# Will this change to a Trainium2 kernel pass its check?

The kernel runs 3 model parts in a row (w2v, aftf, olmo1) on the 8 cores of one Trainium2 chip. It is written with Tile and Bass and kept as a source tree under src/, which a build step joins into one file. The check builds it, runs it in the instruction-level simulator with the race detector on, and compares the outputs with a reference. The source before the change passes.

## The change

~~~diff
--- a/src/aftf/mix.py
+++ b/src/aftf/mix.py
@@ -10,13 +10,13 @@
     for k in range(8):
         step = nc.tensor.matmul(ps, lhsT=a[w][:, k, :], rhs=x[:, k], start=k == 0 and bias_row is None, stop=k == 7)
     return ps, s.pe.tick(step)
-def flip(K, s, bank, src, dst, ready):
-    nc, ps = K.nc, K.A.half(bank)
+def flip(K, s, ps, src, dst, ready):
+    nc = K.nc
     s.pe.wait(ready)
     for r in range(4):
         step = nc.tensor.transpose(ps[:, 128 * r : 128 * r + 128], src[:, 128 * r : 128 * r + 128], K.A["ident"][:, :])
     s.dve.wait(s.pe.tick(step))
-    return s.dve.tick(nc.vector.tensor_copy(dst[:, :, :], ps[:, 0:512].rearrange("p (r f) -> p r f", r=4)))
+    return s.dve.tick(nc.vector.tensor_copy(dst[:, :, :], ps.rearrange("p (r f) -> p r f", r=4)))
 def weigh(K, s, bank, src, ready):
     nc = K.nc
     s.pe.wait(ready)
@@ -37,15 +37,15 @@
         v, full = project(K, s, 1, "wv2")
         s.dve.wait(full, heavy)
         both = s.dve.tick(nc.vector.scalar_tensor_tensor(out=hvT[:, :], in0=v, scalar=vec[:, BV : BV + 1], in1=heT[:, :], op0=ALU.add, op1=ALU.mult))
-        he = flip(K, s, 4, heT, heN, heavy)
+        he = flip(K, s, a.half(3)[:, 0:512], heT, heN, heavy)
         q, full = project(K, s, 2, "wq2")
         s.act.wait(full)
         gate = s.act.tick(nc.scalar.activation(out=sig[:, :], in_=q, func=ACTF.Sigmoid, bias=vec[:, BQ : BQ + 1], scale=1.0))
-        hv = flip(K, s, 5, hvT, hvN, both)
-        s.dve.wait(weigh(K, s, 6, heN, he))
-        part = s.dve.tick(nc.vector.reciprocal(rden[:, :], a.bank(6)))
-        s.dve.wait(weigh(K, s, 7, hvN, hv), part)
-        part = s.dve.tick(nc.vector.tensor_tensor(out=rden[:, :], in0=rden[:, :], in1=a.bank(7), op=ALU.mult))
+        hv = flip(K, s, a.half(3)[:, 512:1024], hvT, hvN, both)
+        s.dve.wait(weigh(K, s, 4, heN, he))
+        part = s.dve.tick(nc.vector.reciprocal(rden[:, :], a.bank(4)))
+        s.dve.wait(weigh(K, s, 5, hvN, hv), part)
+        part = s.dve.tick(nc.vector.tensor_tensor(out=rden[:, :], in0=rden[:, :], in1=a.bank(5), op=ALU.mult))
         s.dve.wait(part, gate)
         dst = a["mix2_s"][:, :, :].rearrange("p s (h i) -> p h s i", h=2)
         for h in range(2):
@@ -53,6 +53,6 @@
             step = nc.vector.tensor_tensor(out=dst[:, h], in0=two(rden), in1=two(sig), op=ALU.mult)
         s.dve.tick(step)
         s.last(s.pe, a["x1_d"], a["wk2"], a["wv2"], a["wq2"], a["bkrow"], a["ones"], a["ident"], a["nearT"])
-        s.last(s.dve, heT, hvT, sig, heN, hvN, rden, a["mix2_s"], vec, m, *a.pair)
+        s.last(s.dve, heT, hvT, sig, heN, hvN, rden, a["mix2_s"], vec, m, *a.pair[0:3])
         s.last(s.act, heT, sig, vec, m, a.pair[1])
 
--- a/src/aftf/near.py
+++ b/src/aftf/near.py
@@ -13,7 +13,7 @@
             s.pool.wait(ready)
             masked.append(s.pool.tick(nc.gpsimd.affine_select(out=diag, in_=diag, pattern=[[-1, 128]], compare_op=ALU.is_ge, fill=0.0, base=0, channel_multiplier=1)))
         for r in range(4):
-            ps = a.half(6 + r % 2)
+            ps = a.half(4 + r % 2)
             s.pe.wait(*masked, *emptied[r - 2 : r - 1])
             for t in range(r, 4):
                 step = nc.tensor.transpose(ps[:, 128 * t : 128 * t + 128], pos[:, t, 128 * r : 128 * r + 128], a["ident"][:, :])
@@ -21,5 +21,5 @@
             emptied.append(s.dve.tick(nc.vector.tensor_copy(nearT[:, r, 128 * r : 512], ps[:, 128 * r : 512])))
         s.last(s.pe, pos, a["ident"])
         s.last(s.act, m)
-        s.last(s.dve, nearT, a.pair[3])
+        s.last(s.dve, nearT, a.pair[2])
 
--- a/src/common/mlp.py
+++ b/src/common/mlp.py
@@ -3,41 +3,56 @@
 def chunks(T):
     n = 8 if 8 * T <= 512 else 4
     return [(r, n) for r in range(0, 8, n)]
-def up(K, p, tiles=range(4)):
-    nc, a = K.nc, K.A
-    h, w, hid, T = a[p.hd], a[p.wup], a[p.hid], p.T
-    steps = [(j, r0, nr) for j in tiles for r0, nr in chunks(T)]
-    used = a.pair[0 : (min(len(steps), 4) + 1) // 2]
-    with section(K, "up_" + p.hid) as s:
-        gelus = []
-        for i, (j, r0, nr) in enumerate(steps):
-            ps = a.bank(i % 4)[:, 0 : nr * T]
-            s.pe.wait(*gelus[i - 4 : i - 3])
+class Banks:
+    def __init__(self, K, s):
+        self.K, self.s, self.i, self.emptied = K, s, 0, []
+    def take(self, n):
+        self.s.pe.wait(*self.emptied[-2:-1] if self.i > 1 else ())
+        self.i += 1
+        return self.K.A.bank(6 + (self.i - 1) % 2)[:, 0:n]
+    def give(self, mark):
+        self.emptied.append(mark)
+        return mark
+def up(K, s, p, banks, tiles):
+    nc, a, T = K.nc, K.A, p.T
+    h, w, hid = a[p.hd], a[p.wup], a[p.hid]
+    for j in tiles:
+        for r0, nr in chunks(T):
+            ps = banks.take(nr * T)
             for k in range(8):
                 cols = h[:, r0 : r0 + nr, T * k : T * k + T]
                 mm = nc.tensor.matmul(ps, lhsT=w[:, k, 128 * j : 128 * j + 128], rhs=cols, start=k == 0, stop=k == 7)
             s.act.wait(s.pe.tick(mm))
-            b = a[p.vec][:, p.bup + j : p.bup + j + 1]
-            gelus.append(s.act.tick(nc.scalar.activation(out=hid[:, j, r0 * T : r0 * T + nr * T], in_=ps, func=ACTF.Gelu_apprx_tanh, bias=b)))
-        s.last(s.pe, h, w)
-        s.last(s.act, hid, a[p.vec], *used)
-def down(K, p, tiles=range(8)):
-    nc, a = K.nc, K.A
-    w, hid, out, T = a[p.wdn], a[p.hid], a[p.ps], p.T
-    steps = [(j, r0, nr) for j in tiles for r0, nr in chunks(T)]
-    used = a.pair[2 : 2 + (min(len(steps), 4) + 1) // 2]
-    with section(K, "down_" + p.hid) as s:
-        emptied = []
-        for i, (j, r0, nr) in enumerate(steps):
-            ps = a.bank(4 + i % 4)[:, 0 : nr * T]
-            s.pe.wait(*emptied[i - 4 : i - 3])
+            b, out = a[p.vec][:, p.bup + j : p.bup + j + 1], hid[:, j, r0 * T : r0 * T + nr * T]
+            banks.give(s.act.tick(nc.scalar.activation(out=out, in_=ps, func=ACTF.Gelu_apprx_tanh, bias=b)))
+            yield
+def down(K, s, p, banks, tiles):
+    nc, a, T = K.nc, K.A, p.T
+    w, hid, out = a[p.wdn], a[p.hid], a[p.ps]
+    s.pe.wait(*banks.emptied[-1:])
+    for j in tiles:
+        for r0, nr in chunks(T):
+            ps = banks.take(nr * T)
             for k in range(4):
                 mm = nc.tensor.matmul(ps, lhsT=w[:, k, 128 * j : 128 * j + 128], rhs=hid[:, k, r0 * T : r0 * T + nr * T], start=k == 0, stop=k == 3)
-            e, copy = ((s.dve, nc.vector.tensor_copy), (s.act, nc.scalar.copy))[i % 2]
+            e, copy = ((s.dve, nc.vector.tensor_copy), (s.act, nc.scalar.copy))[banks.i % 2]
             e.wait(s.pe.tick(mm))
-            dst, src = out[:, r0 : r0 + nr, T * j : T * j + T], ps.rearrange("p (s t) -> p s t", t=T)
-            emptied.append(e.tick(copy(dst, src)))
-        s.last(s.pe, w, hid)
-        for e in (s.dve, s.act):
-            s.last(e, out, *used)
+            banks.give(e.tick(copy(out[:, r0 : r0 + nr, T * j : T * j + T], ps.rearrange("p (s t) -> p s t", t=T))))
+            yield
+def run(K, p, ups=(), downs=(), beside=None, loads=()):
+    a = K.A
+    with section(K, f"mlp_{p.hid}_{len(ups)}{len(downs)}") as s:
+        banks, other = Banks(K, s), beside and beside(K, s)
+        for n, steps in ((2, up(K, s, p, banks, ups)), (1, down(K, s, p, banks, downs))):
+            for i, _ in enumerate(steps):
+                if banks.i == 1:
+                    K.stream.put(K, s, loads, (s.pe, 1))
+                for _ in range(n if other else 0):
+                    other.step()
+        if other:
+            other.close()
+        s.last(s.pe, *([a[p.hd], a[p.wup]] if ups else []), *([a[p.wdn]] if downs else []), a[p.hid])
+        s.last(s.act, a[p.hid], *([a[p.vec]] if ups else []), a.pair[3], *([a[p.ps]] if downs else []))
+        if downs:
+            s.last(s.dve, a[p.ps], a.pair[3])
 
--- a/src/common/section.py
+++ b/src/common/section.py
@@ -16,7 +16,8 @@
                 self.engine.wait_ge(clock.sem, n)
 class Section:
     def __init__(self, nc, sems, done):
-        self.done, self.at_end = done, []
+        self.done, self.at_end, self.loads = done, [], {}
+        self.sp = Clock(nc.sync, None)
         self.clocks = [Clock(getattr(nc, e), s) for e, s in zip(ENGINES, sems)]
         self.pe, self.act, self.dve, self.pool = self.clocks
     def free(self, mark, *tensors):
--- a/src/common/stream.py
+++ b/src/common/stream.py
@@ -1,20 +1,23 @@
-from src.common.section import whole
+from src.common.section import section, whole
 RING = 4
 class Stream:
     def __init__(self, tc):
         self.ring = [tc.alloc_semaphore(f"load{i}") for i in range(RING)]
         self.turn = 0
+    def put(self, K, s, loads, *marks):
+        s.sp.wait(*marks)
+        for tensor, dst, src in loads:
+            sem = self.ring[self.turn % RING]
+            n = s.loads.get(sem.num, 0)
+            if self.turn >= RING:
+                K.nc.sync.wait_ge(sem, n)
+            s.loads[sem.num] = n + 16
+            K.nc.sync.dma_start(out=dst, in_=src).then_inc(sem, 16)
+            s.done.setdefault((sem, n + 16), []).append(whole(tensor))
+            self.turn += 1
     def issue(self, K, name, loads):
-        done, count = {}, [0] * RING
-        with K.tc.tile_critical(name="load_" + name, done=done):
-            for tensor, dst, src in loads:
-                i = self.turn % RING
-                if self.turn >= RING:
-                    K.nc.sync.wait_ge(self.ring[i], count[i])
-                count[i] += 16
-                K.nc.sync.dma_start(out=dst, in_=src).then_inc(self.ring[i], 16)
-                done.setdefault((self.ring[i], count[i]), []).append(whole(tensor))
-                self.turn += 1
+        with section(K, "load_" + name) as s:
+            self.put(K, s, loads)
 def folded(K, name, src, k=8):
     t = K.A[name]
     return t, whole(t), K.ins[src][:, :].rearrange("(p k) n -> p k n", k=k)
--- a/src/olmo1/plan.py
+++ b/src/olmo1/plan.py
@@ -3,8 +3,8 @@
 GATE_AT = (0, 46, 86, 70)
 DOWN_AT = (26, 34, 181, 143)
 PLAN = {
-    **{f"gate{i}": (GATE_AT[i] * KB, (128, 2, 8, 256), BF16, (6, 6, 12, 13)[i], 16) for i in range(4)},
-    **{f"upw{i}": (GATE_AT[i] * KB + 8 * KB, (128, 2, 8, 256), BF16, (6, 6, 12, 13)[i], 16) for i in range(4)},
+    **{f"gate{i}": (GATE_AT[i] * KB, (128, 2, 8, 256), BF16, (8, 9, 12, 13)[i], 16) for i in range(4)},
+    **{f"upw{i}": (GATE_AT[i] * KB + 8 * KB, (128, 2, 8, 256), BF16, (8, 9, 12, 13)[i], 16) for i in range(4)},
     **{f"dn{i}": (DOWN_AT[i] * KB, (128, 8, 2, 256), BF16, (15, 15, 14, 14)[i], 17) for i in range(4)},
     "z3_s": (67 * KB, (128, 16, 32), BF16, 15, 16),
     "z3_d": (135 * KB, (128, 8, 512), BF16, 15, 16),
--- a/src/schedule.py
+++ b/src/schedule.py
@@ -26,58 +26,52 @@
     load_(K, "first", load.first(K))
     load.vectors(K)
     consts.make(K)
-    load_(K, "second", load.second(K) + aftf_load.early(K))
-    load.biases(K)
-    aftf_load.vectors(K)
-    olmo1_load.vectors(K)
     with exchange.round_of(K, 8, "h0_d0", "h0_d1", "mixA_d", "mixB_d", "hA_d", "hB_d", "pA_d", "x1_d"):
+        w2v_enter.run(K, 0)
+        load.cast(K)
         for b in range(2):
-            w2v_enter.run(K, b)
             project.columns(K, w2v_enter.COLUMNS[b])
-            exchange.gather(K, a[f"h0_d{b}"][:, :, :], a[f"h0_s{b}"][:, :, :].rearrange("p k t -> p (k t)"))
+            gather_rows(K, f"h0_d{b}", f"h0_s{b}")
+            if b == 0:
+                w2v_enter.run(K, 1)
+        qkv.run(K, 0)
+        qkv.run(K, 1, load.second(K) + aftf_load.early(K))
+        load.biases(K)
         load.residual(K)
-        qkv.run(K, 0)
-        qkv.run(K, 1)
         attend.run(K, w2v.A, (0, 1))
-        exchange.scatter(K, a["mixA_d"][:, :, :], a["mixA_s"][:, :, :])
-        attend.run(K, w2v.B, (0,))
+        scatter(K, "mixA_d", "mixA_s")
+        aftf_load.vectors(K)
+        olmo1_load.vectors(K)
         aftf_load.biases(K)
         project.run(K, A)
         project.columns(K, A)
-        exchange.gather(K, a["hA_d"][:, :, :], a["hA_s"][:, :, :].rearrange("p k t -> p (k t)"))
-        attend.run(K, w2v.B, (1,))
-        exchange.scatter(K, a["mixB_d"][:, :, :], a["mixB_s"][:, :, :])
-        mlp.up(K, A)
-        load_(K, "olmo1_0", olmo1_load.gate_up(K, 0) + olmo1_load.gate_up(K, 1))
-        mlp.down(K, A)
-        exchange.scatter(K, a["pA_d"][:, :, :], a["pA_s"][:, :, :])
+        gather_rows(K, "hA_d", "hA_s")
+        mlp.run(K, A, range(4), range(8), beside=lambda K, s: attend.Attend(K, s, w2v.B, (0, 1)))
+        scatter(K, "pA_d", "pA_s")
+        scatter(K, "mixB_d", "mixB_s")
+        near.run(K)
         project.run(K, B)
+        finish.run(K, A)
+        load_(K, "aftf_late", aftf_load.late(K) + olmo1_load.gate_up(K, 0))
+        enter.run(K, a["yA"])
         project.columns(K, B)
-        exchange.gather(K, a["hB_d"][:, :, :], a["hB_s"][:, :, :].rearrange("p k t -> p (k t)"))
-        near.run(K)
-        load_(K, "aftf_late", aftf_load.late(K))
-        finish.run(K, A)
-        enter.run(K, a["yA"])
-        mlp.up(K, B, (0, 1))
+        gather_rows(K, "hB_d", "hB_s")
         project.columns(K, aftf_groups.ENTER)
-        exchange.gather(K, a["x1_d"][:, :, :], a["x1_s"][:, :, :].rearrange("p k t -> p (k t)"))
-    mlp.up(K, B, (2, 3))
+        gather_rows(K, "x1_d", "x1_s")
+    mlp.run(K, B, range(4), loads=olmo1_load.gate_up(K, 1))
     with exchange.round_of(K, 5, "y0_root", "mix2_d", "h2_d", "p2_d", "pB_d"):
+        mix.run(K)
+        scatter(K, "mix2_d", "mix2_s")
         stores.send_stripes(K, a["y0_root"], w2v.A.stripes, a["yA"])
-        mlp.down(K, B, (0, 1))
-        mix.run(K)
-        exchange.scatter(K, a["mix2_d"][:, :, :], a["mix2_s"][:, :, :])
-        mlp.down(K, B, (2, 3, 4))
+        mlp.run(K, B, downs=(0, 1, 2, 3, 4))
         project.run(K, C)
-        mlp.down(K, B, (5, 6))
+        mlp.run(K, B, downs=(5, 6))
         project.columns(K, C)
-        exchange.gather(K, a["h2_d"][:, :, :], a["h2_s"][:, :, :].rearrange("p k t -> p (k t)"))
-        mlp.down(K, B, (7,))
-        exchange.scatter(K, a["pB_d"][:, :, :], a["pB_s"][:, :, :])
-        load_(K, "olmo1_2", olmo1_load.gate_up(K, 2) + olmo1_load.gate_up(K, 3))
-        mlp.up(K, C)
-        mlp.down(K, C)
-        exchange.scatter(K, a["p2_d"][:, :, :], a["p2_s"][:, :, :])
+        gather_rows(K, "h2_d", "h2_s")
+        mlp.run(K, B, downs=(7,))
+        scatter(K, "pB_d", "pB_s")
+        mlp.run(K, C, range(4), range(8), loads=olmo1_load.gate_up(K, 2) + olmo1_load.gate_up(K, 3))
+        scatter(K, "p2_d", "p2_s")
     with exchange.round_of(K, 3, "y0_root", "y1_root", "z3_d"):
         finish.run(K, B)
         load_(K, "olmo1_4", olmo1_load.down(K, 0) + olmo1_load.down(K, 1) + olmo1_load.down(K, 2) + olmo1_load.down(K, 3))
@@ -89,7 +83,7 @@
         stores.send_stripes(K, a["y1_root"], ((0, 1), (256, 1)), a["y2"])
     down.selector(K)
     with exchange.round_of(K, 6, "res3", "hid3_d0", "hid3_d1", "hid3_d2", "hid3_d3", "y2_root"):
-        exchange.scatter(K, a["res3"][:, :, :], a["y2c"][:, :, :])
+        scatter(K, "res3", "y2c")
         for q in range(4):
             gateup.quarter(K, q)
             exchange.gather(K, a[f"hid3_d{q}"][:, :, :], a[f"hid3_s{q}"][:, :, :].rearrange("p j t -> p (j t)"))
@@ -98,4 +92,8 @@
         down.run(K)
         stores.send_columns(K, a["y2_root"], a["y3"])
     stores.store(K, 2, a["y2_root"])
+def gather_rows(K, dst, src):
+    exchange.gather(K, K.A[dst][:, :, :], K.A[src][:, :, :].rearrange("p k t -> p (k t)"))
+def scatter(K, dst, src):
+    exchange.scatter(K, K.A[dst][:, :, :], K.A[src][:, :, :])
 
--- a/src/w2v/attend.py
+++ b/src/w2v/attend.py
@@ -10,25 +10,32 @@
         stop = min(end, (q // 256 + 1) * 256)
         yield q - g.spans[b][0], q // 256, q % 256 // 32, (stop - q) // 32
         q = stop
-def run(K, g, blocks):
-    a, todo = K.A, [u for b in blocks for u in units(g, b)]
-    n = len(todo)
-    ends = {sum(u[0] <= b for u in todo): b for b in blocks}
-    with section(K, f"attend{g.name}{blocks[0]}") as s:
-        exps, scaled, flipped, copied = [], [], [], []
-        for i in range(n + 5):
-            if i < n:
-                exps.append(weigh(K, s, g, todo[i], i, exps[i - 2 : i - 1], flipped[i - 4 : i - 3]))
-            if 0 <= i - 1 < n:
-                scaled.append(scale(K, s, i - 1, exps[i - 1]))
-            if 0 <= i - 3 < n:
-                flipped.append(flip(K, s, i - 3, scaled[i - 3], copied[i - 5 : i - 4]))
-            if 0 <= i - 4 < n:
-                copied.append(copy(K, s, todo[i - 4], i - 4, flipped[i - 4]))
-            if i - 4 in ends:
-                mix(K, s, g, ends[i - 4], copied[i - 6 : i - 4])
+class Attend:
+    def __init__(self, K, s, g, blocks):
+        self.K, self.s, self.g, self.blocks, self.i = K, s, g, blocks, 0
+        self.todo = [u for b in blocks for u in units(g, b)]
+        self.ends = {sum(u[0] <= b for u in self.todo): b for b in blocks}
+        self.exps, self.scaled, self.flipped, self.copied, self.mixed = [], [], [], [], []
+    def step(self):
+        K, s, g, i, n, copied = self.K, self.s, self.g, self.i, len(self.todo), self.copied
+        if i < n:
+            self.exps.append(weigh(K, s, g, self.todo[i], i, self.exps[i - 2 : i - 1], self.flipped[i - 4 : i - 3]))
+        if 0 <= i - 1 < n:
+            self.scaled.append(scale(K, s, i - 1, self.exps[i - 1]))
+        if 0 <= i - 3 < n:
+            self.flipped.append(flip(K, s, i - 3, self.scaled[i - 3], copied[i - 4 : i - 3]))
+        if 0 <= i - 4 < n:
+            copied.append(copy(K, s, self.todo[i - 4], i - 4, self.flipped[i - 4]))
+        if i - 4 in self.ends:
+            self.mixed.append(mix(K, s, g, self.ends[i - 4], copied[i - 6 : i - 4], self.mixed[-1:]))
+        self.i += 1
+        return self.i < n + 5
+    def close(self):
+        while self.step():
+            pass
+        s, g, a, blocks = self.s, self.g, self.K.A, self.blocks
         s.last(s.pe, a["q" + g.name], a["kT"], a["v"], a["ident"], *(a[f"p{i}"] for i in range(4)), *(a[f"pT{2 * b + e}"] for b in blocks for e in range(2)))
-        s.last(s.dve, a[f"mix{g.name}_s"], a["att1"], a.pair[2], a.pair[3])
+        s.last(s.dve, a[f"mix{g.name}_s"], a["att1"], a.pair[2])
         s.last(s.act, a.pair[0], a.pair[1], a.pair[2])
 def weigh(K, s, g, unit, i, pair_free, p_free):
     nc, a = K.nc, K.A
@@ -52,7 +59,7 @@
     s.dve.wait(s.dve.tick(nc.vector.reciprocal(st[:, 2:3], st[:, 1:2])))
     return s.dve.tick(nc.vector.tensor_scalar(out=p[:, :], in0=p[:, :], scalar1=st[:, 2:3], scalar2=None, op0=ALU.mult))
 def flip(K, s, i, ready, bank_free):
-    nc, p, ps = K.nc, K.A[f"p{i % 4}"], K.A.half(4 + i % 2)
+    nc, p, ps = K.nc, K.A[f"p{i % 4}"], K.A.half(4)
     s.pe.wait(ready, *bank_free)
     for r in range(5):
         step = nc.tensor.transpose(ps[:, 128 * r : 128 * r + 128], p[:, 128 * r : 128 * r + 128], K.A["ident"][:, :])
@@ -60,17 +67,17 @@
 def copy(K, s, unit, i, ready):
     nc, a = K.nc, K.A
     b, e, _, c = unit
-    cols = a.half(4 + i % 2)[:, 0:640].rearrange("p (r t) -> p r t", r=5)
+    cols = a.half(4)[:, 0:640].rearrange("p (r t) -> p r t", r=5)
     clock, put = (s.dve, nc.vector.tensor_copy) if i % 4 == 3 else (s.act, nc.scalar.copy)
     clock.wait(ready)
     if e is None:
         put(a[f"pT{2 * b}"][:, :, c : c + 64], cols[:, :, 0:64])
         return clock.tick(put(a[f"pT{2 * b + 1}"][:, :, c : c + 64], cols[:, :, 64:128]))
     return clock.tick(put(a[f"pT{2 * b + e}"][:, :, c : c + 128], cols))
-def mix(K, s, g, b, ready):
+def mix(K, s, g, b, ready, bank_free):
     nc, a, n = K.nc, K.A, g.spans[b][1]
-    out = a.pair[3][:, b, 0:n]
-    s.pe.wait(*ready)
+    out = a.bank(5)[:, 0:n]
+    s.pe.wait(*ready, *bank_free)
     for r in range(5):
         for e in range(2):
             rows = slice(64 * e, 64 * e + 64)
@@ -80,5 +87,8 @@
         dst = a[f"mix{g.name}_s"][:, s0 : s0 + ns, 32 * h : 32 * h + 32]
         src = out[:, c : c + 32 * ns].rearrange("p (s i) -> p s i", i=32)
         step = nc.vector.tensor_copy(dst, src)
-    s.dve.tick(step)
+    return s.dve.tick(step)
+def run(K, g, blocks):
+    with section(K, f"attend{g.name}{blocks[0]}") as s:
+        Attend(K, s, g, blocks).close()
 
--- a/src/w2v/groups.py
+++ b/src/w2v/groups.py
@@ -7,5 +7,5 @@
         T=g.mine, mix=f"mix{n}_d", w="wo1", x="x" + n, z="zg", h=f"h{n}_s", scratch="stg1", row="AB".index(n), vec="vec1", gain=GM, bias=BM, eps=EPS,
         after="bd1", bank=bank, hd=f"h{n}_d", wup="wup1", hid="hid" + n, bup=BUP, wdn="wdn1", ps=f"p{n}_s", pd=f"p{n}_d", y="y" + n, all=f"y{n}_all",
     )
-GROUP = {"A": names(A, 0), "B": names(B, 4)}
+GROUP = {"A": names(A, 0), "B": names(B, 0)}
 
--- a/src/w2v/load.py
+++ b/src/w2v/load.py
@@ -22,7 +22,8 @@
     for name, c, n in (("g_a", GA, 8), ("b_a", BA, 8), ("b_q", BQ, 1), ("b_k", BK, 1), ("b_v", BV, 1), ("g_m", GM, 8), ("b_m", BM, 8)):
         nc.scalar.dma_start(out=s[:, c : c + n], in_=i["w2v_" + name][:].rearrange("(p k) -> p k", k=n))
     nc.scalar.dma_start(out=s[:, BUP : BUP + 4], in_=i["w2v_b_up"][:].rearrange("(j p) -> p j", p=128), allow_slow_non_contiguous=True)
-    nc.gpsimd.tensor_copy(K.A["vec1"][:, 0:39], s[:, 0:39])
+def cast(K):
+    K.nc.gpsimd.tensor_copy(K.A["vec1"][:, 0:39], K.A["vec1_b"][:, 0:39])
 def biases(K):
     nc, i, a = K.nc, K.ins, K.A
     nc.scalar.dma_start(out=a["bo1"][:, :], in_=i["w2v_b_o"][:].unsqueeze(0).broadcast_to([96, 1024]))
--- a/src/w2v/plan.py
+++ b/src/w2v/plan.py
@@ -8,15 +8,15 @@
     "wk1": (123 * KB, (128, 8, 128), BF16, 0, 1),
     "wv1": (125 * KB, (128, 8, 128), BF16, 0, 1),
     "vT": (190 * KB, (128, 640), BF16, 1, 1),
-    "qA": (46 * KB, (128, 512), BF16, 1, 5),
-    "qB": (47 * KB, (128, 768), BF16, 1, 5),
-    "kT": (48 * KB + 512, (128, 1280), BF16, 1, 5),
-    "v": (51 * KB, (128, 10, 128), BF16, 1, 5),
-    "p0": (54 * KB, (128, 640), BF16, 2, 5),
-    "p1": (54 * KB + 1280, (128, 640), BF16, 2, 5),
-    "p2": (54 * KB + 2560, (128, 640), BF16, 2, 5),
-    "p3": (54 * KB + 3840, (128, 640), BF16, 2, 5),
-    **{f"pT{i}": ((164, 181)[i // 2] * KB + 4480 * (i % 2), (128, 5, 448), BF16, 2, 5) for i in range(4)},
+    "qA": (46 * KB, (128, 512), BF16, 1, 6),
+    "qB": (47 * KB, (128, 768), BF16, 1, 6),
+    "kT": (48 * KB + 512, (128, 1280), BF16, 1, 6),
+    "v": (51 * KB, (128, 10, 128), BF16, 1, 6),
+    "p0": (54 * KB, (128, 640), BF16, 2, 6),
+    "p1": (54 * KB + 1280, (128, 640), BF16, 2, 6),
+    "p2": (54 * KB + 2560, (128, 640), BF16, 2, 6),
+    "p3": (54 * KB + 3840, (128, 640), BF16, 2, 6),
+    **{f"pT{i}": ((0, 181)[i // 2] * KB + 4480 * (i % 2), (128, 5, 448), BF16, 2, 6) for i in range(4)},
     "wo1": (70 * KB, (128, 8, 1024), BF16, 0, 7),
     "wup1": (86 * KB, (128, 8, 512), BF16, 0, 9),
     "wdn1": (94 * KB, (128, 4, 1024), BF16, 0, 11),
@@ -46,7 +46,7 @@
     "bd1": (68 * KB, (96, 1024), BF16, 0, 13),
     "st1": (62 * KB + 512, (128, 2, 16), F32, 0, 1),
     "stg1": (197 * KB + 768, (128, 2, 16), F32, 4, 13),
-    "att1": (63 * KB, (128, 20, 4), F32, 2, 5),
+    "att1": (63 * KB, (128, 20, 4), F32, 2, 6),
     "zg": (64 * KB, (96, 1024), BF16, 4, 7),
 }
 
--- a/src/w2v/qkv.py
+++ b/src/w2v/qkv.py
@@ -4,11 +4,12 @@
 from src.w2v.load import BK, BQ, BV
 def parts(h, k):
     return h[:, :, 80 * k : 80 * k + 64], h[:, :, 80 * k + 64 : 80 * k + 80]
-def run(K, b):
+def run(K, b, loads=()):
     nc, a = K.nc, K.A
     h, vec, kT, v = a[f"h0_d{b}"], a["vec1"], a["kT"], a["v"]
     with section(K, f"qkv{b}") as s:
         vT = biased(K, s, a["vT"], 0, a.pair[0], BV, s.pe.tick(columns(K, a.pair[0], "wv1", h)))
+        K.stream.put(K, s, loads, vT)
         biased(K, s, kT, BLOCK * b, a.pair[1], BK, s.pe.tick(columns(K, a.pair[1], "wk1", h)))
         queries(K, s, b, s.pe.tick(columns(K, a.pair[2], "wq1", h)))
         s.pe.wait(vT)
~~~

## Review

The diff reorders src/schedule.py, merges the A MLP with the B attention in one section, on separate PSUM banks, and moves several plan lifetimes. Which files does src/ hold, so that the placement, section and stream code can be found?

~~~text
$ wc -l src/*
    1 src/NAME
    3 src/aftf/config.py
   14 src/aftf/enter.py
    7 src/aftf/groups.py
   22 src/aftf/load.py
   57 src/aftf/mix.py
   24 src/aftf/near.py
   37 src/aftf/plan.py
  206 src/build.py
   28 src/common/arena.py
   15 src/common/consts.py
   21 src/common/context.py
   37 src/common/exchange.py
   16 src/common/finish.py
   42 src/common/mlp.py
   16 src/common/norms.py
   37 src/common/project.py
   38 src/common/section.py
   11 src/common/stores.py
   23 src/common/stream.py
    5 src/common/types.py
    6 src/main.py
    2 src/olmo1/config.py
   26 src/olmo1/down.py
   31 src/olmo1/enter.py
   22 src/olmo1/gateup.py
   15 src/olmo1/load.py
   22 src/olmo1/plan.py
  100 src/schedule.py
    8 src/shards.py
   83 src/w2v/attend.py
   22 src/w2v/config.py
   15 src/w2v/enter.py
   10 src/w2v/groups.py
   33 src/w2v/load.py
   51 src/w2v/plan.py
   44 src/w2v/qkv.py
 1150 total
~~~

The listing gave 37 files, 36 of them Python, with src/common/arena.py and src/common/section.py as the places for memory and waits. The change extends the Section class of src/common/section.py, 38 lines, with loads and an sp clock. How are waits, ticks, done marks and last releases built there?

~~~text
$ cat -n src/common/section.py | sed -n '1,38p'
1	from contextlib import contextmanager
2	ENGINES = ("tensor", "scalar", "vector", "gpsimd")
3	def whole(t):
4	    return t[tuple(slice(None) for _ in t.shape)]
5	class Clock:
6	    def __init__(self, engine, sem):
7	        self.engine, self.sem, self.n, self.seen = engine, sem, 0, {}
8	    def tick(self, step):
9	        step.then_inc(self.sem, 1)
10	        self.n += 1
11	        return self, self.n
12	    def wait(self, *marks):
13	        for clock, n in marks:
14	            if self.seen.get(clock, 0) < n:
15	                self.seen[clock] = n
16	                self.engine.wait_ge(clock.sem, n)
17	class Section:
18	    def __init__(self, nc, sems, done):
19	        self.done, self.at_end = done, []
20	        self.clocks = [Clock(getattr(nc, e), s) for e, s in zip(ENGINES, sems)]
21	        self.pe, self.act, self.dve, self.pool = self.clocks
22	    def free(self, mark, *tensors):
23	        self.done.setdefault((mark[0].sem, mark[1]), []).extend(map(whole, tensors))
24	    def last(self, clock, *tensors):
25	        self.at_end.append((clock, tensors))
26	    def close(self):
27	        for clock, tensors in self.at_end:
28	            self.free((clock, clock.n), *tensors)
29	        for c in self.clocks:
30	            if c.n:
31	                self.done.setdefault((c.sem, c.n), [])
32	@contextmanager
33	def section(K, name):
34	    done = {}
35	    with K.nc.named_scope(name), K.tc.tile_critical(name=name, done=done):
36	        s = Section(K.nc, K.sems, done)
37	        yield s
38	        s.close()
~~~

The same listing named src/common/arena.py, 28 lines, which likely places the tiles of the plans. How are SBUF bytes and PSUM pairs, halves and banks handed out, and what do the two last numbers of a plan entry mean?

~~~text
$ cat -n src/common/arena.py | sed -n '1,28p'
1	from src.common.types import BF16, F32
2	SIZE = 205 * 1024
3	PAIRS = 4
4	def width(shape, dtype):
5	    n = 4 if dtype == F32 else 2
6	    for d in shape[1:]:
7	        n *= d
8	    return n
9	def check(plan):
10	    rows = [(o, o + width(s, t), a, b, n) for n, (o, s, t, a, b) in plan.items()]
11	    for i, (lo, hi, a, b, n) in enumerate(rows):
12	        assert hi <= SIZE and lo % 32 == 0, f"{n} ends at {hi}"
13	        for lo2, hi2, a2, b2, n2 in rows[:i]:
14	            assert hi <= lo2 or hi2 <= lo or b < a2 or b2 < a, f"{n} and {n2} share bytes in stages {max(a, a2)}..{min(b, b2)}"
15	class Arena:
16	    def __init__(self, nc, slab, plan):
17	        check(plan)
18	        base = nc.lookup_mloc(slab).addr
19	        self.t = {n: nc.alloc_sbuf_tensor_at(n, list(s), t, offset=base + o) for n, (o, s, t, _, _) in plan.items()}
20	        for name, shape in (("y0_root", [1280, 1024]), ("y1_root", [512, 1024]), ("y2_root", [256, 2048])):
21	            self.t[name] = nc.dram_tensor(name, shape, BF16)
22	        self.pair = [nc.alloc_psum_tensor(f"pair{i}", [128, 2, 512], F32) for i in range(PAIRS)]
23	    def __getitem__(self, name):
24	        return self.t[name]
25	    def bank(self, i):
26	        return self.pair[i // 2][:, i % 2, :]
27	    def half(self, i):
28	        return self.pair[i // 2][:, i % 2, :].bitcast(BF16)
~~~

Section lines 5 to 38 issue bare semaphore waits, keep a seen table per clock and pass a done dictionary to tile_critical; arena line 19 places tensors at fixed offsets, and lines 9 to 14 refuse plan entries that share bytes in overlapping declared stages. Which pages in docs/ describe how a critical block is ordered against other instructions and against addresses that two tensors share?

~~~text
$ grep -rnE 'tile_critical|manual_schedule|done=' docs
(library or docs, not printed)
~~~

The grep pointed to docs/trainium-docs/programming-models/02-tile.md lines 118 to 184. What rules bind a body with done=: values counted from entry, left-out tensors, and shared memory?

~~~text
$ cat -n docs/trainium-docs/programming-models/02-tile.md | sed -n '114,190p'
(library or docs, not printed)
~~~

The page says that Tile adds no waits between the instructions of a body, and that the kernel has to order them against each other. For the memory side, src/w2v/plan.py carries the offsets and stage ranges that the change edits for qA to pT3 and att1. Which tensors does it place, at which offsets and in which stages?

~~~text
$ cat -n src/w2v/plan.py | sed -n '1,51p'
1	from src.common.types import BF16, F32
2	KB = 1024
3	PLAN = {
4	    **{f"xe{b}": ((155 + 2 * b) * KB, (80, 1024), BF16, 0, 0) for b in range(2)},
5	    **{f"h0_s{b}": (159 * KB + 1280 * b, (128, 8, 80), BF16, 0, 1) for b in range(2)},
6	    **{f"h0_d{b}": (10 * KB * b, (128, 8, 640), BF16, 0, 1) for b in range(2)},
7	    "wq1": (121 * KB, (128, 8, 128), BF16, 0, 1),
8	    "wk1": (123 * KB, (128, 8, 128), BF16, 0, 1),
9	    "wv1": (125 * KB, (128, 8, 128), BF16, 0, 1),
10	    "vT": (190 * KB, (128, 640), BF16, 1, 1),
11	    "qA": (46 * KB, (128, 512), BF16, 1, 5),
12	    "qB": (47 * KB, (128, 768), BF16, 1, 5),
13	    "kT": (48 * KB + 512, (128, 1280), BF16, 1, 5),
14	    "v": (51 * KB, (128, 10, 128), BF16, 1, 5),
15	    "p0": (54 * KB, (128, 640), BF16, 2, 5),
16	    "p1": (54 * KB + 1280, (128, 640), BF16, 2, 5),
17	    "p2": (54 * KB + 2560, (128, 640), BF16, 2, 5),
18	    "p3": (54 * KB + 3840, (128, 640), BF16, 2, 5),
19	    **{f"pT{i}": ((164, 181)[i // 2] * KB + 4480 * (i % 2), (128, 5, 448), BF16, 2, 5) for i in range(4)},
20	    "wo1": (70 * KB, (128, 8, 1024), BF16, 0, 7),
21	    "wup1": (86 * KB, (128, 8, 512), BF16, 0, 9),
22	    "wdn1": (94 * KB, (128, 4, 1024), BF16, 0, 11),
23	    "xA": (102 * KB, (64, 1024), F32, 0, 8),
24	    "xB": (106 * KB, (96, 1024), F32, 0, 13),
25	    "xAb": (110 * KB, (64, 1024), BF16, 0, 1),
26	    "xBb": (112 * KB, (96, 1024), BF16, 0, 1),
27	    "mixA_s": (114 * KB, (128, 8, 64), BF16, 2, 4),
28	    "mixA_d": (115 * KB, (128, 8, 64), BF16, 0, 4),
29	    "mixB_s": (116 * KB, (128, 8, 96), BF16, 3, 7),
30	    "mixB_d": (117 * KB + 512, (128, 8, 96), BF16, 0, 7),
31	    "hA_s": (121 * KB, (128, 8, 64), BF16, 4, 6),
32	    "hB_s": (122 * KB, (128, 8, 96), BF16, 7, 9),
33	    "hA_d": (127 * KB, (128, 8, 512), BF16, 0, 6),
34	    "hB_d": (143 * KB, (128, 8, 768), BF16, 0, 9),
35	    "hidA": (155 * KB, (128, 4, 512), BF16, 6, 6),
36	    "hidB": (159 * KB, (128, 4, 768), BF16, 9, 11),
37	    "pA_s": (165 * KB, (128, 8, 512), BF16, 6, 8),
38	    "pA_d": (173 * KB, (128, 8, 512), BF16, 0, 8),
39	    "pB_s": (181 * KB, (128, 8, 768), BF16, 11, 13),
40	    "pB_d": (143 * KB, (128, 8, 768), BF16, 11, 13),
41	    "yA": (193 * KB, (64, 1024), BF16, 8, 10),
42	    "yB": (195 * KB, (96, 1024), BF16, 13, 14),
43	    "vec1_b": (199 * KB, (128, 40), BF16, 0, 0),
44	    "vec1": (197 * KB, (128, 40), F32, 0, 13),
45	    "bo1": (66 * KB, (96, 1024), BF16, 0, 1),
46	    "bd1": (68 * KB, (96, 1024), BF16, 0, 13),
47	    "st1": (62 * KB + 512, (128, 2, 16), F32, 0, 1),
48	    "stg1": (197 * KB + 768, (128, 2, 16), F32, 4, 13),
49	    "att1": (63 * KB, (128, 20, 4), F32, 2, 5),
50	    "zg": (64 * KB, (96, 1024), BF16, 4, 7),
51	}
~~~

The plan gives the new pT0 bytes 0 to 4480 to stages 2 to 6 where h0_d0 ends at 1. The hazards are the now single half(4), PSUM pair 2 shared with near and mix, load counts and SP order. Which waits in attend.py guard its halves?

~~~text
$ cat -n src/w2v/attend.py | sed -n '1,80p'
1	from src.common.section import section
2	from src.common.types import ACTF, ALU, AX
3	from src.w2v.config import BLOCK
4	def units(g, b):
5	    q0, n = g.spans[b]
6	    return [(b, e, q0 + 128 * i, 128 * i) for i in range(n // 128) for e in range(2)] + [(b, None, q0 + n - 64, n - 64)]
7	def pieces(g, b):
8	    q, end = g.spans[b][0], sum(g.spans[b])
9	    while q < end:
10	        stop = min(end, (q // 256 + 1) * 256)
11	        yield q - g.spans[b][0], q // 256, q % 256 // 32, (stop - q) // 32
12	        q = stop
13	def run(K, g, blocks):
14	    a, todo = K.A, [u for b in blocks for u in units(g, b)]
15	    n = len(todo)
16	    ends = {sum(u[0] <= b for u in todo): b for b in blocks}
17	    with section(K, f"attend{g.name}{blocks[0]}") as s:
18	        exps, scaled, flipped, copied = [], [], [], []
19	        for i in range(n + 5):
20	            if i < n:
21	                exps.append(weigh(K, s, g, todo[i], i, exps[i - 2 : i - 1], flipped[i - 4 : i - 3]))
22	            if 0 <= i - 1 < n:
23	                scaled.append(scale(K, s, i - 1, exps[i - 1]))
24	            if 0 <= i - 3 < n:
25	                flipped.append(flip(K, s, i - 3, scaled[i - 3], copied[i - 5 : i - 4]))
26	            if 0 <= i - 4 < n:
27	                copied.append(copy(K, s, todo[i - 4], i - 4, flipped[i - 4]))
28	            if i - 4 in ends:
29	                mix(K, s, g, ends[i - 4], copied[i - 6 : i - 4])
30	        s.last(s.pe, a["q" + g.name], a["kT"], a["v"], a["ident"], *(a[f"p{i}"] for i in range(4)), *(a[f"pT{2 * b + e}"] for b in blocks for e in range(2)))
31	        s.last(s.dve, a[f"mix{g.name}_s"], a["att1"], a.pair[2], a.pair[3])
32	        s.last(s.act, a.pair[0], a.pair[1], a.pair[2])
33	def weigh(K, s, g, unit, i, pair_free, p_free):
34	    nc, a = K.nc, K.A
35	    b, e, q0, _ = unit
36	    q, kT, ps, p, st = a["q" + g.name], a["kT"], a.pair[i % 2], a[f"p{i % 4}"], a["att1"][:, i, :]
37	    s.pe.wait(*pair_free)
38	    for half in range(2):
39	        c = BLOCK * b + 320 * half
40	        for e1 in (0, 1) if e is None else (e,):
41	            rows = slice(64 * e1, 64 * e1 + 64)
42	            out, cols = (ps[rows, half, 0:320], slice(q0, q0 + 64)) if e is None else (ps[:, half, 0:320], slice(q0, q0 + 128))
43	            step = nc.tensor.matmul(out, lhsT=q[rows, cols], rhs=kT[rows, c : c + 320], start=True, stop=True)
44	    s.dve.wait(s.pe.tick(step))
45	    top = s.dve.tick(nc.vector.tensor_reduce(out=st[:, 0:1], in_=ps[:, :, 0:320], axis=AX.XY, op=ALU.max, negate=True))
46	    s.act.wait(top, *p_free)
47	    out = p[:, :].rearrange("p (h c) -> p h c", h=2)
48	    return s.act.tick(nc.scalar.activation(out=out, in_=ps[:, :, 0:320], func=ACTF.Exp, bias=st[:, 0:1], scale=1.0, accum_out=st[:, 1:2]))
49	def scale(K, s, i, ready):
50	    nc, p, st = K.nc, K.A[f"p{i % 4}"], K.A["att1"][:, i, :]
51	    s.dve.wait(ready)
52	    s.dve.wait(s.dve.tick(nc.vector.reciprocal(st[:, 2:3], st[:, 1:2])))
53	    return s.dve.tick(nc.vector.tensor_scalar(out=p[:, :], in0=p[:, :], scalar1=st[:, 2:3], scalar2=None, op0=ALU.mult))
54	def flip(K, s, i, ready, bank_free):
55	    nc, p, ps = K.nc, K.A[f"p{i % 4}"], K.A.half(4 + i % 2)
56	    s.pe.wait(ready, *bank_free)
57	    for r in range(5):
58	        step = nc.tensor.transpose(ps[:, 128 * r : 128 * r + 128], p[:, 128 * r : 128 * r + 128], K.A["ident"][:, :])
59	    return s.pe.tick(step)
60	def copy(K, s, unit, i, ready):
61	    nc, a = K.nc, K.A
62	    b, e, _, c = unit
63	    cols = a.half(4 + i % 2)[:, 0:640].rearrange("p (r t) -> p r t", r=5)
64	    clock, put = (s.dve, nc.vector.tensor_copy) if i % 4 == 3 else (s.act, nc.scalar.copy)
65	    clock.wait(ready)
66	    if e is None:
67	        put(a[f"pT{2 * b}"][:, :, c : c + 64], cols[:, :, 0:64])
68	        return clock.tick(put(a[f"pT{2 * b + 1}"][:, :, c : c + 64], cols[:, :, 64:128]))
69	    return clock.tick(put(a[f"pT{2 * b + e}"][:, :, c : c + 128], cols))
70	def mix(K, s, g, b, ready):
71	    nc, a, n = K.nc, K.A, g.spans[b][1]
72	    out = a.pair[3][:, b, 0:n]
73	    s.pe.wait(*ready)
74	    for r in range(5):
75	        for e in range(2):
76	            rows = slice(64 * e, 64 * e + 64)
77	            step = nc.tensor.matmul(out[rows, :], lhsT=a["v"][:, 5 * b + r, rows], rhs=a[f"pT{2 * b + e}"][:, r, 0:n], start=r == 0, stop=r == 4)
78	    s.dve.wait(s.pe.tick(step))
79	    for c, h, s0, ns in pieces(g, b):
80	        dst = a[f"mix{g.name}_s"][:, s0 : s0 + ns, 32 * h : 32 * h + 32]
~~~

attend.py lines 24 to 27 append copied only after flip, so the new slice copied[i - 4 : i - 3] has no entry when flip is called. For the hazard of shared halves in the mixing stage, src/aftf/mix.py, 57 lines, is changed to take half(3) twice and banks 4 and 5. What does it write there, and what does it wait for?

~~~text
$ cat -n src/aftf/mix.py | sed -n '1,57p'
1	from src.aftf.config import BQ, BV
2	from src.common.section import section
3	from src.common.types import ACTF, ALU, AX
4	def project(K, s, bank, w, bias_row=None):
5	    nc, a = K.nc, K.A
6	    x = a["x1_d"][:, :, :].rearrange("p r (k h i) -> p k h r i", k=8, h=2)
7	    ps = a.bank(bank)
8	    if bias_row is not None:
9	        nc.tensor.matmul(ps, lhsT=bias_row, rhs=a["ones"][:, :], start=True, stop=False)
10	    for k in range(8):
11	        step = nc.tensor.matmul(ps, lhsT=a[w][:, k, :], rhs=x[:, k], start=k == 0 and bias_row is None, stop=k == 7)
12	    return ps, s.pe.tick(step)
13	def flip(K, s, bank, src, dst, ready):
14	    nc, ps = K.nc, K.A.half(bank)
15	    s.pe.wait(ready)
16	    for r in range(4):
17	        step = nc.tensor.transpose(ps[:, 128 * r : 128 * r + 128], src[:, 128 * r : 128 * r + 128], K.A["ident"][:, :])
18	    s.dve.wait(s.pe.tick(step))
19	    return s.dve.tick(nc.vector.tensor_copy(dst[:, :, :], ps[:, 0:512].rearrange("p (r f) -> p r f", r=4)))
20	def weigh(K, s, bank, src, ready):
21	    nc = K.nc
22	    s.pe.wait(ready)
23	    for r in range(4):
24	        cols = slice(128 * r, 512)
25	        step = nc.tensor.matmul(K.A.bank(bank)[:, cols], lhsT=src[:, r, :], rhs=K.A["nearT"][:, r, cols], start=r == 0, stop=r == 3, skip_group_check=True)
26	    return s.pe.tick(step)
27	def run(K):
28	    nc, a = K.nc, K.A
29	    vec, m = a["vec2"], a["negmax"]
30	    heT, hvT, sig, heN, hvN, rden = (a[n] for n in ("heT", "hvT", "sig", "heN", "hvN", "rden"))
31	    with section(K, "mix") as s:
32	        k, full = project(K, s, 0, "wk2", a["bkrow"][:, :])
33	        s.dve.wait(full)
34	        top = s.dve.tick(nc.vector.tensor_reduce(out=m[:, 4:5], in_=k, axis=AX.X, op=ALU.max, negate=True))
35	        s.act.wait(top)
36	        heavy = s.act.tick(nc.scalar.activation(out=heT[:, :], in_=k, func=ACTF.Exp, bias=m[:, 4:5], scale=1.0))
37	        v, full = project(K, s, 1, "wv2")
38	        s.dve.wait(full, heavy)
39	        both = s.dve.tick(nc.vector.scalar_tensor_tensor(out=hvT[:, :], in0=v, scalar=vec[:, BV : BV + 1], in1=heT[:, :], op0=ALU.add, op1=ALU.mult))
40	        he = flip(K, s, 4, heT, heN, heavy)
41	        q, full = project(K, s, 2, "wq2")
42	        s.act.wait(full)
43	        gate = s.act.tick(nc.scalar.activation(out=sig[:, :], in_=q, func=ACTF.Sigmoid, bias=vec[:, BQ : BQ + 1], scale=1.0))
44	        hv = flip(K, s, 5, hvT, hvN, both)
45	        s.dve.wait(weigh(K, s, 6, heN, he))
46	        part = s.dve.tick(nc.vector.reciprocal(rden[:, :], a.bank(6)))
47	        s.dve.wait(weigh(K, s, 7, hvN, hv), part)
48	        part = s.dve.tick(nc.vector.tensor_tensor(out=rden[:, :], in0=rden[:, :], in1=a.bank(7), op=ALU.mult))
49	        s.dve.wait(part, gate)
50	        dst = a["mix2_s"][:, :, :].rearrange("p s (h i) -> p h s i", h=2)
51	        for h in range(2):
52	            two = lambda t: t[:, 256 * h : 256 * h + 256].rearrange("p (s i) -> p s i", i=32)
53	            step = nc.vector.tensor_tensor(out=dst[:, h], in0=two(rden), in1=two(sig), op=ALU.mult)
54	        s.dve.tick(step)
55	        s.last(s.pe, a["x1_d"], a["wk2"], a["wv2"], a["wq2"], a["bkrow"], a["ones"], a["ident"], a["nearT"])
56	        s.last(s.dve, heT, hvT, sig, heN, hvN, rden, a["mix2_s"], vec, m, *a.pair)
57	        s.last(s.act, heT, sig, vec, m, a.pair[1])
~~~

For the moved pairs in the near stage, src/aftf/near.py, 24 lines, is changed from halves 6 and 7 to halves 4 and 5. Which waits guard them and which pair does the section release?

~~~text
$ cat -n src/aftf/near.py | sed -n '1,24p'
1	from src.common.section import section
2	from src.common.types import ACTF, ALU, AX
3	def run(K):
4	    nc, a = K.nc, K.A
5	    pos, nearT, m = a["pos"], a["nearT"], a["negmax"]
6	    with section(K, "near") as s:
7	        masked, emptied = [], []
8	        for t in range(4):
9	            top = s.dve.tick(nc.vector.tensor_reduce(out=m[:, t : t + 1], in_=pos[:, t, :], axis=AX.X, op=ALU.max, negate=True))
10	            s.act.wait(top)
11	            ready = s.act.tick(nc.scalar.activation(out=pos[:, t, :], in_=pos[:, t, :], func=ACTF.Exp, bias=m[:, t : t + 1], scale=1.0))
12	            diag = pos[:, t, 128 * t : 128 * t + 128]
13	            s.pool.wait(ready)
14	            masked.append(s.pool.tick(nc.gpsimd.affine_select(out=diag, in_=diag, pattern=[[-1, 128]], compare_op=ALU.is_ge, fill=0.0, base=0, channel_multiplier=1)))
15	        for r in range(4):
16	            ps = a.half(6 + r % 2)
17	            s.pe.wait(*masked, *emptied[r - 2 : r - 1])
18	            for t in range(r, 4):
19	                step = nc.tensor.transpose(ps[:, 128 * t : 128 * t + 128], pos[:, t, 128 * r : 128 * r + 128], a["ident"][:, :])
20	            s.dve.wait(s.pe.tick(step))
21	            emptied.append(s.dve.tick(nc.vector.tensor_copy(nearT[:, r, 128 * r : 512], ps[:, 128 * r : 512])))
22	        s.last(s.pe, pos, a["ident"])
23	        s.last(s.act, m)
24	        s.last(s.dve, nearT, a.pair[3])
~~~

near.py line 17 waits two copies back on halves that become 4 and 5, and line 24 releases the pair: kept by the change. To decide how an unordered overwrite of half(4) would be reported, which pages in docs/ describe the simulator's race detector and its reach over PSUM?

~~~text
$ grep -rnE 'race detect|detect_race|data race|[Rr]ace detector' docs
(library or docs, not printed)
~~~

docs/trainium-docs/memories/02-psum.md line 206 speaks of bank conflicts. Which rule does that page hold for two engines in one bank, on other bytes too, as in mix.py's half(3)?

~~~text
$ cat -n docs/trainium-docs/memories/02-psum.md | sed -n '180,215p'
(library or docs, not printed)
~~~

The page states that unordered accesses by two engines to one PSUM bank and quadrant are reported as a conflict even on different columns. attend.py's flip and mix.py's second flip both meet that rule. Does the check report a race, as these two unguarded writes suggest?

## Verdict

1. The change puts each attention flip and copy in half(4). Before, attend.py lines 55 and 63 alternated halves 4 and 5, and line 25 waited for copied[i - 5 : i - 4], an entry that existed.
2. The new slice is copied[i - 4 : i - 3], but flip still runs before copy in a step (lines 24 to 27). At step i copied holds i - 4 entries, so the slice is empty.
3. No other wait replaces it. The flip of unit i - 3 waits for scaled[i - 3]; weigh waits for exps[i - 2] and flipped[i - 4] (lines 21, 46). The copy of unit i - 4 stands on ACT, behind exp i while i < n, or on DVE, and its one wait in attend.py is for its own flip. PE can overwrite half(4) before that read. Tile adds no waits between the instructions of a body.
4. mix.py: both flips now share half(3). The second waits for both (line 44), ticked before the first flip's DVE copy (line 40). Columns differ, but the PSUM page says unordered accesses by two engines to one bank and quadrant conflict.
5. Closed: near.py line 17 keeps its two-back wait; pT0 and pT1 end at 8960, with h0_d0 ended at stage 1 and gate0 from 8; each MLP bank waits for its use two before.
6. Open: load semaphores and SP order were not followed to the end; a deadlock there weighs less. Step 3 weighs most.

Forecast: data race.

## The check

~~~text
tile_stack_w2v_aftf_olmo1.py: 35 modules, 1009 lines
E   concourse.bass_interp.WorkerRaceCondition: Worker process crashed during simulation: 1 (exit code 1), 2 (exit code 1), 3 (exit code 1), 4 (exit code 1), 5 (exit code 1), 6 (exit code 1), 7 (exit code 1), 8 (exit code 1)
E   Worker 1 raised bass_rust.PsumBankConflict: PSUM bank conflict (core 0): Activation READ(pair2) and the earlier PE WRITE(pair2) both use PSUM bank 4, partitions 0-31, and nothing orders them: the earlier instruction is PE instruction #155 and engine Activation is only synchronized with PE instructions through #139. Two engines may not access one 2048-byte PSUM bank within the same 32-partition quadrant at the same time, reads included and whether or not their bytes overlap (here partitions 0-127 on PE and 0-127 on Activation): the bank is one single-ported RAM per partition and the hardware does not arbitrate. On trn2 the NEFF runs to completion and NRT reports TRAINIUM_NC_ERROR_TYPE_PSUM_COLLISION (NRT_EXEC_COMPLETED_WITH_ERR, code 1004), a colliding read can return corrupted data and a colliding Activation or DVE write is mostly dropped; measured for every pairing of a PE write, an Activation read or write and a DVE read or write in one block, clean across quadrants and across banks. Order the two with a semaphore wait, or put them on different banks. (neuron-cc's scheduler fen
E   Prior Instruction I-633 :  PE Matmult out=[dt.bfloat16@pair2_set+128:[[2048, 128], [1, 128]]] in=[dt.bfloat16@timed_kernel/ident_94_set:[[128, 128], [1, 128]], dt.bfloat16@timed_kernel/p3_115_set+128:[[640, 128], [1, 128]]] start_tensor_calc=True stop_tensor_calc=True is_transpose=True tile_size=(128, 128) tile_position=(0, 0)  layer=timed_kernel/attendA0
E   Current Instruction I-599 : ACT TensorCopy wait:S[DMAHOSTGEN0_88]>=16 out=[dt.bfloat16@timed_kernel/pT0_116_set:[[2240, 128], [448, 5], [1, 128]]] in=[dt.bfloat16@pair2_set:[[2048, 128], [1, 640]]]  update:S[steps_scalar]++1 layer=timed_kernel/attendA0
E   Prior WRITE AP: PhysicalAccessPattern(ap=[[2048, 128], [1, 128]], offset=128, dtype=dt.bfloat16, dynamic_ap_info=None, memref='pair2', memsetref='pair2_set', shape_register=None, bass_ap=None)
E   Current READ AP: PhysicalAccessPattern(ap=[[2048, 128], [1, 640]], offset=0, dtype=dt.bfloat16, dynamic_ap_info=None, memref='pair2', memsetref='pair2_set', shape_register=None, bass_ap=None)
E   Prior Instruction Traceback:
E     File "test_sim_stack_w2v_aftf_olmo1.py", line 1161, in test_tile_stack_w2v_aftf_olmo1
E       _rtest()
E     File "test_sim_stack_w2v_aftf_olmo1.py", line 867, in test_tile_stack_w2v_aftf_olmo1
E       _ret = tile_stack_w2v_aftf_olmo1_kernel(tc, ins, outs)
E     File "src/main.py:6, in tile_stack_w2v_aftf_olmo1_kernel
E       schedule__run(tc, ins, outs)
E     File "src/schedule.py:22, in schedule__run
E       schedule__stages(K)
E     File "src/schedule.py:41, in schedule__stages
E       w2v_attend__run(K, w2v_config__A, (0, 1))
E     File "src/w2v/attend.py:93, in w2v_attend__run
E       w2v_attend__Attend(K, s, g, blocks).close()
E     File "src/w2v/attend.py:34, in close
E       while self.step():
E     File "src/w2v/attend.py:26, in step
E       self.flipped.append(w2v_attend__flip(K, s, i - 3, self.scaled[i - 3], copied[i - 4 : i - 3]))
E     File "src/w2v/attend.py:65, in w2v_attend__flip
E       step = nc.tensor.transpose(ps[:, 128 * r : 128 * r + 128], p[:, 128 * r : 128 * r + 128], K.A["ident"][:, :])
E   Current Instruction Traceback:
E     File "test_sim_stack_w2v_aftf_olmo1.py", line 1161, in test_tile_stack_w2v_aftf_olmo1
E       _rtest()
E     File "test_sim_stack_w2v_aftf_olmo1.py", line 867, in test_tile_stack_w2v_aftf_olmo1
E       _ret = tile_stack_w2v_aftf_olmo1_kernel(tc, ins, outs)
E     File "src/main.py:6, in tile_stack_w2v_aftf_olmo1_kernel
E       schedule__run(tc, ins, outs)
E     File "src/schedule.py:22, in schedule__run
E       schedule__stages(K)
E     File "src/schedule.py:41, in schedule__stages
E       w2v_attend__run(K, w2v_config__A, (0, 1))
E     File "src/w2v/attend.py:93, in w2v_attend__run
E       w2v_attend__Attend(K, s, g, blocks).close()
E     File "src/w2v/attend.py:34, in close
E       while self.step():
...
E       copied.append(w2v_attend__copy(K, s, self.todo[i - 4], i - 4, self.flipped[i - 4]))
E     File "src/w2v/attend.py:76, in w2v_attend__copy
E       return clock.tick(put(a[f"pT{2 * b + e}"][:, :, c : c + 128], cols))
E   (The other workers' errors are in this exception's `raised`, and on stderr.)
1 failed
~~~

## Finding the cause

Yes: PE transpose I-633 writes bank 4 in attendA0, the ACT copy I-599 reads it, and nothing orders them, with flip called at attend.py line 26. Which changed lines stand around that call, and where does copy come?

~~~text
$ cat -n src/w2v/attend.py | sed -n '13,92p'
13	class Attend:
14	    def __init__(self, K, s, g, blocks):
15	        self.K, self.s, self.g, self.blocks, self.i = K, s, g, blocks, 0
16	        self.todo = [u for b in blocks for u in units(g, b)]
17	        self.ends = {sum(u[0] <= b for u in self.todo): b for b in blocks}
18	        self.exps, self.scaled, self.flipped, self.copied, self.mixed = [], [], [], [], []
19	    def step(self):
20	        K, s, g, i, n, copied = self.K, self.s, self.g, self.i, len(self.todo), self.copied
21	        if i < n:
22	            self.exps.append(weigh(K, s, g, self.todo[i], i, self.exps[i - 2 : i - 1], self.flipped[i - 4 : i - 3]))
23	        if 0 <= i - 1 < n:
24	            self.scaled.append(scale(K, s, i - 1, self.exps[i - 1]))
25	        if 0 <= i - 3 < n:
26	            self.flipped.append(flip(K, s, i - 3, self.scaled[i - 3], copied[i - 4 : i - 3]))
27	        if 0 <= i - 4 < n:
28	            copied.append(copy(K, s, self.todo[i - 4], i - 4, self.flipped[i - 4]))
29	        if i - 4 in self.ends:
30	            self.mixed.append(mix(K, s, g, self.ends[i - 4], copied[i - 6 : i - 4], self.mixed[-1:]))
31	        self.i += 1
32	        return self.i < n + 5
33	    def close(self):
34	        while self.step():
35	            pass
36	        s, g, a, blocks = self.s, self.g, self.K.A, self.blocks
37	        s.last(s.pe, a["q" + g.name], a["kT"], a["v"], a["ident"], *(a[f"p{i}"] for i in range(4)), *(a[f"pT{2 * b + e}"] for b in blocks for e in range(2)))
38	        s.last(s.dve, a[f"mix{g.name}_s"], a["att1"], a.pair[2])
39	        s.last(s.act, a.pair[0], a.pair[1], a.pair[2])
40	def weigh(K, s, g, unit, i, pair_free, p_free):
41	    nc, a = K.nc, K.A
42	    b, e, q0, _ = unit
43	    q, kT, ps, p, st = a["q" + g.name], a["kT"], a.pair[i % 2], a[f"p{i % 4}"], a["att1"][:, i, :]
44	    s.pe.wait(*pair_free)
45	    for half in range(2):
46	        c = BLOCK * b + 320 * half
47	        for e1 in (0, 1) if e is None else (e,):
48	            rows = slice(64 * e1, 64 * e1 + 64)
49	            out, cols = (ps[rows, half, 0:320], slice(q0, q0 + 64)) if e is None else (ps[:, half, 0:320], slice(q0, q0 + 128))
50	            step = nc.tensor.matmul(out, lhsT=q[rows, cols], rhs=kT[rows, c : c + 320], start=True, stop=True)
51	    s.dve.wait(s.pe.tick(step))
52	    top = s.dve.tick(nc.vector.tensor_reduce(out=st[:, 0:1], in_=ps[:, :, 0:320], axis=AX.XY, op=ALU.max, negate=True))
53	    s.act.wait(top, *p_free)
54	    out = p[:, :].rearrange("p (h c) -> p h c", h=2)
55	    return s.act.tick(nc.scalar.activation(out=out, in_=ps[:, :, 0:320], func=ACTF.Exp, bias=st[:, 0:1], scale=1.0, accum_out=st[:, 1:2]))
56	def scale(K, s, i, ready):
57	    nc, p, st = K.nc, K.A[f"p{i % 4}"], K.A["att1"][:, i, :]
58	    s.dve.wait(ready)
59	    s.dve.wait(s.dve.tick(nc.vector.reciprocal(st[:, 2:3], st[:, 1:2])))
60	    return s.dve.tick(nc.vector.tensor_scalar(out=p[:, :], in0=p[:, :], scalar1=st[:, 2:3], scalar2=None, op0=ALU.mult))
61	def flip(K, s, i, ready, bank_free):
62	    nc, p, ps = K.nc, K.A[f"p{i % 4}"], K.A.half(4)
63	    s.pe.wait(ready, *bank_free)
64	    for r in range(5):
65	        step = nc.tensor.transpose(ps[:, 128 * r : 128 * r + 128], p[:, 128 * r : 128 * r + 128], K.A["ident"][:, :])
66	    return s.pe.tick(step)
67	def copy(K, s, unit, i, ready):
68	    nc, a = K.nc, K.A
69	    b, e, _, c = unit
70	    cols = a.half(4)[:, 0:640].rearrange("p (r t) -> p r t", r=5)
71	    clock, put = (s.dve, nc.vector.tensor_copy) if i % 4 == 3 else (s.act, nc.scalar.copy)
72	    clock.wait(ready)
73	    if e is None:
74	        put(a[f"pT{2 * b}"][:, :, c : c + 64], cols[:, :, 0:64])
75	        return clock.tick(put(a[f"pT{2 * b + 1}"][:, :, c : c + 64], cols[:, :, 64:128]))
76	    return clock.tick(put(a[f"pT{2 * b + e}"][:, :, c : c + 128], cols))
77	def mix(K, s, g, b, ready, bank_free):
78	    nc, a, n = K.nc, K.A, g.spans[b][1]
79	    out = a.bank(5)[:, 0:n]
80	    s.pe.wait(*ready, *bank_free)
81	    for r in range(5):
82	        for e in range(2):
83	            rows = slice(64 * e, 64 * e + 64)
84	            step = nc.tensor.matmul(out[rows, :], lhsT=a["v"][:, 5 * b + r, rows], rhs=a[f"pT{2 * b + e}"][:, r, 0:n], start=r == 0, stop=r == 4)
85	    s.dve.wait(s.pe.tick(step))
86	    for c, h, s0, ns in pieces(g, b):
87	        dst = a[f"mix{g.name}_s"][:, s0 : s0 + ns, 32 * h : 32 * h + 32]
88	        src = out[:, c : c + 32 * ns].rearrange("p (s i) -> p s i", i=32)
89	        step = nc.vector.tensor_copy(dst, src)
90	    return s.dve.tick(step)
91	def run(K, g, blocks):
92	    with section(K, f"attend{g.name}{blocks[0]}") as s:
~~~

The message leaves open the other sharing of one bank, half(3) in the changed src/aftf/mix.py. Which mark does its second flip wait for, and is the DVE copy of the first flip behind that mark?

~~~text
$ cat -n src/aftf/mix.py | sed -n '13,57p'
13	def flip(K, s, ps, src, dst, ready):
14	    nc = K.nc
15	    s.pe.wait(ready)
16	    for r in range(4):
17	        step = nc.tensor.transpose(ps[:, 128 * r : 128 * r + 128], src[:, 128 * r : 128 * r + 128], K.A["ident"][:, :])
18	    s.dve.wait(s.pe.tick(step))
19	    return s.dve.tick(nc.vector.tensor_copy(dst[:, :, :], ps.rearrange("p (r f) -> p r f", r=4)))
20	def weigh(K, s, bank, src, ready):
21	    nc = K.nc
22	    s.pe.wait(ready)
23	    for r in range(4):
24	        cols = slice(128 * r, 512)
25	        step = nc.tensor.matmul(K.A.bank(bank)[:, cols], lhsT=src[:, r, :], rhs=K.A["nearT"][:, r, cols], start=r == 0, stop=r == 3, skip_group_check=True)
26	    return s.pe.tick(step)
27	def run(K):
28	    nc, a = K.nc, K.A
29	    vec, m = a["vec2"], a["negmax"]
30	    heT, hvT, sig, heN, hvN, rden = (a[n] for n in ("heT", "hvT", "sig", "heN", "hvN", "rden"))
31	    with section(K, "mix") as s:
32	        k, full = project(K, s, 0, "wk2", a["bkrow"][:, :])
33	        s.dve.wait(full)
34	        top = s.dve.tick(nc.vector.tensor_reduce(out=m[:, 4:5], in_=k, axis=AX.X, op=ALU.max, negate=True))
35	        s.act.wait(top)
36	        heavy = s.act.tick(nc.scalar.activation(out=heT[:, :], in_=k, func=ACTF.Exp, bias=m[:, 4:5], scale=1.0))
37	        v, full = project(K, s, 1, "wv2")
38	        s.dve.wait(full, heavy)
39	        both = s.dve.tick(nc.vector.scalar_tensor_tensor(out=hvT[:, :], in0=v, scalar=vec[:, BV : BV + 1], in1=heT[:, :], op0=ALU.add, op1=ALU.mult))
40	        he = flip(K, s, a.half(3)[:, 0:512], heT, heN, heavy)
41	        q, full = project(K, s, 2, "wq2")
42	        s.act.wait(full)
43	        gate = s.act.tick(nc.scalar.activation(out=sig[:, :], in_=q, func=ACTF.Sigmoid, bias=vec[:, BQ : BQ + 1], scale=1.0))
44	        hv = flip(K, s, a.half(3)[:, 512:1024], hvT, hvN, both)
45	        s.dve.wait(weigh(K, s, 4, heN, he))
46	        part = s.dve.tick(nc.vector.reciprocal(rden[:, :], a.bank(4)))
47	        s.dve.wait(weigh(K, s, 5, hvN, hv), part)
48	        part = s.dve.tick(nc.vector.tensor_tensor(out=rden[:, :], in0=rden[:, :], in1=a.bank(5), op=ALU.mult))
49	        s.dve.wait(part, gate)
50	        dst = a["mix2_s"][:, :, :].rearrange("p s (h i) -> p h s i", h=2)
51	        for h in range(2):
52	            two = lambda t: t[:, 256 * h : 256 * h + 256].rearrange("p (s i) -> p s i", i=32)
53	            step = nc.vector.tensor_tensor(out=dst[:, h], in0=two(rden), in1=two(sig), op=ALU.mult)
54	        s.dve.tick(step)
55	        s.last(s.pe, a["x1_d"], a["wk2"], a["wv2"], a["wq2"], a["bkrow"], a["ones"], a["ident"], a["nearT"])
56	        s.last(s.dve, heT, hvT, sig, heN, hvN, rden, a["mix2_s"], vec, m, *a.pair[0:3])
57	        s.last(s.act, heT, sig, vec, m, a.pair[1])
~~~

The second flip at mix.py line 44 waits for both, ticked at line 39, ahead of the DVE copy behind he at line 40; so its half(3) is unguarded too. Do two edits, copy ahead of flip in attend.py and he as the mark in mix.py, make the check pass?

PsumBankConflict names bank 4 of pair2 in attendA0: PE transposes (src/w2v/attend.py line 65) write half(4), the ACT copy (line 76) reads it, and nothing orders the two. The change put each unit on half(4) and made flip wait for copied[i - 4 : i - 3], but line 26 evaluates this slice before line 28 appends that entry. At step i copied holds i - 4 entries, so the slice is empty and flip waits for no copy. The same fault of two engines in one bank stands in src/aftf/mix.py: line 44 writes half(3) after waiting for both (line 39) and not for the DVE copy that he marks (line 40). With copy ahead of flip the slice holds its mark; he comes after both on the DVE clock, so it covers hvT and the bank.

~~~diff
--- a/src/aftf/mix.py
+++ b/src/aftf/mix.py
@@ -41,7 +41,7 @@
         q, full = project(K, s, 2, "wq2")
         s.act.wait(full)
         gate = s.act.tick(nc.scalar.activation(out=sig[:, :], in_=q, func=ACTF.Sigmoid, bias=vec[:, BQ : BQ + 1], scale=1.0))
-        hv = flip(K, s, a.half(3)[:, 512:1024], hvT, hvN, both)
+        hv = flip(K, s, a.half(3)[:, 512:1024], hvT, hvN, he)
         s.dve.wait(weigh(K, s, 4, heN, he))
         part = s.dve.tick(nc.vector.reciprocal(rden[:, :], a.bank(4)))
         s.dve.wait(weigh(K, s, 5, hvN, hv), part)
--- a/src/w2v/attend.py
+++ b/src/w2v/attend.py
@@ -22,10 +22,10 @@
             self.exps.append(weigh(K, s, g, self.todo[i], i, self.exps[i - 2 : i - 1], self.flipped[i - 4 : i - 3]))
         if 0 <= i - 1 < n:
             self.scaled.append(scale(K, s, i - 1, self.exps[i - 1]))
+        if 0 <= i - 4 < n:
+            copied.append(copy(K, s, self.todo[i - 4], i - 4, self.flipped[i - 4]))
         if 0 <= i - 3 < n:
             self.flipped.append(flip(K, s, i - 3, self.scaled[i - 3], copied[i - 4 : i - 3]))
-        if 0 <= i - 4 < n:
-            copied.append(copy(K, s, self.todo[i - 4], i - 4, self.flipped[i - 4]))
         if i - 4 in self.ends:
             self.mixed.append(mix(K, s, g, self.ends[i - 4], copied[i - 6 : i - 4], self.mixed[-1:]))
         self.i += 1
~~~

The bank conflict in attendA0 should go away, since each flip then waits for the copy before it, and the two flips of the mix section are ordered in half(3). The kernel likely passes; the load semaphores and the SP order, which were not followed to the end, remain the risk.

~~~text
tile_stack_w2v_aftf_olmo1.py: 35 modules, 1009 lines
Relative error of output 0 in the simulator: 3.563e-03
Relative error of output 1 in the simulator: 4.766e-03
Relative error of output 2 in the simulator: 5.773e-03
1 passed
~~~

The fix was run again with one part left out at a time (lines of the changed kernel):
- src/aftf/mix.py:44: needed; without it: E   concourse.bass_interp.WorkerRaceCondition: Worker process crashed during simulation: 1 (exit code 1), 2 (exit code 1), 3 (exit code 1), 4 (exit code 1), 5 (exit code 1), 6 (exit code 1), 7 (exit c
- src/w2v/attend.py:25: needed; without it: E   concourse.bass_interp.WorkerFailure: Worker process crashed during simulation: 1 (exit code 1), 2 (exit code 1), 3 (exit code 1), 4 (exit code 1), 5 (exit code 1), 6 (exit code 1), 7 (exit code 1)
- src/w2v/attend.py:27: needed; without it: E   concourse.bass_interp.WorkerRaceCondition: Worker process crashed during simulation: 1 (exit code 1), 2 (exit code 1), 3 (exit code 1), 4 (exit code 1), 5 (exit code 1), 6 (exit code 1), 7 (exit c

## Why

In the changed src/w2v/attend.py every transpose goes to half(4), but line 26 takes flip's slice of copied before line 28 appends the previous unit's copy. The slice is empty, so PE can overwrite half(4) before copy reads it; the first run reports PsumBankConflict in attendA0, a PE write against an ACT read of bank 4. In src/aftf/mix.py the second flip shares half(3) and waits for both, ticked before the first flip's DVE copy. With copy ahead of flip and he as the mark, the check passed; without the mix.py edit it raised WorkerRaceCondition, cut off before any bank. No run combined the mix.py edit with the first run's attend.py order.

Before the change and in the passing version, flip reused an attention half with its previous copy's mark in the slice; in the first run that slice was empty.

Read before the verdict: src/common/section.py:1-38, src/common/arena.py:1-28, docs/trainium-docs/programming-models/02-tile.md:114-190, src/w2v/plan.py:1-51, src/w2v/attend.py:1-80, src/aftf/mix.py:1-57, src/aftf/near.py:1-24, docs/trainium-docs/memories/02-psum.md:180-215.
